# Will this change to a Trainium2 kernel pass its check?

The kernel runs 3 model parts in a row (gpt2xl, stablelm, starcoder3) on the 8 cores of one Trainium2 chip. It is written with Tile and Bass and kept as a source tree under src/, which a build step joins into one file. The check builds it, runs it in the instruction-level simulator with the race detector on, and compares the outputs with a reference. The source before the change passes.

## The change

~~~diff
--- a/src/gpt2xl/attention.py
+++ b/src/gpt2xl/attention.py
@@ -22,7 +22,7 @@
     turned = cx.arena.bank("tr", [128, u.j + 1, 128], BF16)
     for b in range(u.j + 1):
         mm.transpose(cx, turned[:, b, :], u.p[:, 128 * b : 128 * b + 128])
-    u.pt = cx.arena.tile("pt", [128, u.j + 1, 128], BF16, u.at % 3)
+    u.pt = cx.arena.tile("pt", [128, u.j + 1, 128], BF16, u.at % 2)
     evac.copy(cx, u.pt, turned)
 def values(cx, st, u):
     if u.h == 0:
--- a/src/gpt2xl/head24.py
+++ b/src/gpt2xl/head24.py
@@ -8,8 +8,10 @@
     cx.nc.gpsimd.memset(st.q24[64:128], 0.0)
     st.k24 = cx.arena.tile("k24", [128, 768], BF16)
     cx.nc.gpsimd.memset(st.k24[64:128], 0.0)
-    st.keys24 = cx.arena.tile("keys24", [96, 768], F32)
-    cx.nc.gpsimd.iota(st.keys24, [[16, 8], [128, 6], [1, 16]], base=0, channel_multiplier=0, allow_small_or_imprecise_dtypes=True)
+    keys = cx.arena.tile("keys24", [96, 768], F32)
+    cx.nc.gpsimd.iota(keys, [[16, 8], [128, 6], [1, 16]], base=0, channel_multiplier=0, allow_small_or_imprecise_dtypes=True)
+    st.mask24 = cx.arena.tile("mask24", [96, 768], BF16)
+    cx.nc.vector.tensor_scalar(st.mask24, keys, st.tok24, MASKED, ALU.is_gt, ALU.mult)
 def project(cx, st):
     w = st.w24
     acc = cx.arena.bank("acc", [96, 2, 64], F32)
@@ -20,8 +22,6 @@
     acc = cx.arena.bank("acc", [64, 96], F32)
     mm.accumulate(cx, acc, [(w[k][:, 0, :], st.hTo[:, k, :]) for k, _ in KP])
     qkv.scaled(cx, st.q24[0:64], acc, cx.vec("q24")[0:64])
-    st.mask24 = cx.arena.tile("mask24", [96, 768], BF16)
-    cx.nc.vector.tensor_scalar(st.mask24, st.keys24, st.tok24, MASKED, ALU.is_gt, ALU.mult)
     yield
 def attend(cx, st):
     nc, ident, kv = cx.nc, cx.consts.ident, cx.ex.boxes["kv24"]
--- a/src/gpt2xl/ln1.py
+++ b/src/gpt2xl/ln1.py
@@ -8,7 +8,7 @@
             t = st.x[j] = cx.arena.tile("xo", [96, D], BF16)
             cx.stream.load(t, [(t[OWN * i : OWN * i + OWN], x[cx.own(128 * i, OWN, OWN), :]) for i in range(TILES)], queues)
         else:
-            t = st.x[j] = cx.arena.tile("x", [128, D], BF16, j)
+            t = st.x[j] = cx.arena.tile("x", [128, D], BF16, j % 5)
             cx.stream.load(t, [(t, x[128 * j : 128 * j + 128, :])], queues)
 def start(cx, st):
     st.hT = cx.arena.tile("hT", [128, 13, 768], BF16)
@@ -22,7 +22,7 @@
     st.stats |= {j: (box[:, j, 0:1], box[:, j, 1:2]) for j in range(TILES)}
 def normalize(cx, st, js):
     for j in js:
-        n = st.n[j] = cx.arena.tile("no" if j == "own" else "n", list(st.x[j].shape), BF16, 0 if j == "own" else j % 4)
+        n = st.n[j] = cx.arena.tile("no" if j == "own" else "n", list(st.x[j].shape), BF16, 0 if j == "own" else j % 3)
         norms.normalize(cx, n, st.x[j], *st.stats[j], act=j in (1, 3, 5))
         yield
 def columns(cx, st, js, ring):
--- a/src/gpt2xl/plan.py
+++ b/src/gpt2xl/plan.py
@@ -3,29 +3,29 @@
 from src.common.context import BF16, F32
 from src.common.stream import Weights
 from src.gpt2xl.config import CHUNKS, D, FF_LOCAL, FF_OWN, LAST_HEAD, QKV, own_span, span
-LN2_PHASES = {"A": ("attn", "attn"), "B": ("ob", "mlpA")}
+LN2_PHASES = {"A": ("qkv", "qkv"), "B": ("ob", "dn")}
 REGIONS = [
-    Region("x", 3200, "ln1", "qkv", 6), Region("n", 3200, "ln1", "qkv", 4), Region("xo", 3200, "ln1", "qkv"), Region("no", 3200, "ln1", "qkv"),
+    Region("x", 3200, "ln1", "qkv", 5), Region("n", 3200, "ln1", "qkv", 3), Region("xo", 3200, "ln1", "qkv"), Region("no", 3200, "ln1", "qkv"),
     Region("hT", 19968, "ln1", "qkv"), Region("hTo", 2496, "ln1", "qkv"), Region("xbT", 4992, "ln1", "ob"),
     Region("w3", 14976, "ln1", "qkv"), Region("w2", 3328, "ln1", "qkv"), Region("w24", 4992, "ln1", "qkv"), Region("wo", 41600, "ln1", "ob"),
-    Region("wup", 19968, "ln1", "mlpB"), Region("wupL", 6656, "ln1", "mlpA"),
+    Region("wup", 19968, "ln1", "mlpB"), Region("wupL", 6656, "ln1", "dn"),
     Region("wdn", 19200, "attn", "l3c"), Region("wdnL", 6400, "attn", "l3c"),
     Region("qk", 1536, "ln1", "attn", 5), Region("v", 2304, "ln1", "attn"),
-    Region("p", 1536, "qkv", "attn", 3), Region("pt", 1536, "qkv", "attn", 3), Region("mixr", 384, "qkv", "attn", 2),
+    Region("p", 1536, "qkv", "attn", 3), Region("pt", 1536, "qkv", "attn", 2), Region("mixr", 384, "qkv", "attn", 2),
     Region("small", 32, "ln1", "l3c", 9),
-    Region("p24", 1536, "attn", "attn"), Region("pt24", 1536, "attn", "attn"),
+    Region("p24", 1536, "qkv", "qkv"), Region("pt24", 1536, "qkv", "qkv"),
     Region("kvr", 256, "qkv", "attn"), Region("q24", 192, "ln1", "attn"), Region("k24", 1536, "ln1", "attn"),
-    Region("mask24", 1536, "qkv", "attn"), Region("keys24", 3072, "ln1", "qkv"), Region("tok24", 4, "ln1", "qkv"),
-    Region("mixT", 2496, "ln1", "ob"), Region("h2o", 2496, "attn", "mlpA"),
-    Region("hidA", 3072, "mlpA", "mlpA"), Region("hidB", 6144, "mlpB", "l3c"), Region("hidL", 384, "attn", "l3c"),
-    Region("part", 4096, "mlpA", "l3c", 2), Region("xd", 4992, "attn", "l3c"),
-    Region("y0T", 2496, "mlpA", "l3c"), Region("y0r", 3200, "mlpA", "l3c"), Region("y0rB", 3200, "l3b", "l3c", 2),
+    Region("mask24", 1536, "ln1", "qkv"), Region("keys24", 3072, "ln1", "ln1"), Region("tok24", 4, "ln1", "ln1"),
+    Region("mixT", 2496, "ln1", "ob"), Region("h2o", 2496, "qkv", "dn"),
+    Region("hidA", 3072, "attn", "dn"), Region("hidB", 6144, "mlpB", "l3c"), Region("hidL", 384, "qkv", "l3c"),
+    Region("part", 4096, "dn", "l3c", 2), Region("xd", 4992, "qkv", "l3c"),
+    Region("y0T", 2496, "dn", "l3c"), Region("y0r", 3200, "dn", "l3c"), Region("y0rB", 3200, "l3b", "l3c", 2),
     Region("bv", 384, "ln1", "qkv"), Region("bkv", 256, "ln1", "qkv"),
     *(Region("ln2" + c + s, n * own_span(c)[1] * 13, *LN2_PHASES[c]) for c in CHUNKS for s, n in (("_x", 4), ("_t", 4), ("_sq", 2))),
     *(Region("ln2" + c + s, 4 * own_span(c)[1], *LN2_PHASES[c]) for c in CHUNKS for s in ("_mean", "_rstd", "_bits")),
 ]
-BOXES = {"stats1": ([128, 6, 2], "ln1", "qkv", F32), "kv24": ([96, 8, 128], "ln1", "attn"), "mix": ([128, 8, QKV], "ln1", "ob"), "h2A": ([128, 8, 13, 32], "ln1", "mlpA")}
-MIDDLE_BOXES = {"stats2": ([128, 2, 2], "ob", "l2n", F32), "h2B": ([128, 8, 13, 64], "ob", "mlpB"), **{f"part{j}": ([128, D], "ob", "mlpA") for j in (0, 1)},
+BOXES = {"stats1": ([128, 6, 2], "ln1", "qkv", F32), "kv24": ([96, 8, 128], "ln1", "attn"), "mix": ([128, 8, QKV], "ln1", "ob"), "h2A": ([128, 8, 13, 32], "ln1", "attn")}
+MIDDLE_BOXES = {"stats2": ([128, 2, 2], "ob", "l2n", F32), "h2B": ([128, 8, 13, 64], "ob", "mlpB"), **{f"part{j}": ([128, D], "ob", "dn") for j in (0, 1)},
                 "y0_0": ([128, D], "ob", "l3a"), "y0_1": ([128, D], "ob", "l2n")}
 LATE_BOXES = {f"part{j}": ([128, D], "l3a", "l3c") for j in range(2, 6)}
 PUSHES, MIDDLE_PUSHES, LATE_PUSHES = 1 + 1 + 6 + 1, 1 + 2 + 2 + 1, 8
--- a/src/schedule.py
+++ b/src/schedule.py
@@ -11,7 +11,7 @@
 from src.stablelm import down as down2, gate_up, norm as norm2, output as output2, plan as plan2
 from src.stablelm.config import D as D2
 from src.starcoder3 import cache, mix, norm as norm3, oproj as oproj3, plan as plan3, qkv as qkv3, scores
-PHASES = ["ln1", "qkv", "attn", "ob", "mlpA", "mlpB", "l2n", "l2a", "l2b", "l3a", "l3b", "l3c"]
+PHASES = ["ln1", "qkv", "attn", "ob", "dn", "mlpB", "l2n", "l2a", "l2b", "l3a", "l3b", "l3c"]
 RINGS = {"acc": [(0, 1), (1, 1)], "tr": [(2, 1)], "mix": [(3, 1)], "wide": [(4, 2), (6, 2)], "half": [(4, 1), (6, 1)],
          "quad": [(4, 1), (5, 1), (6, 1), (7, 1)], "odd": [(5, 1), (7, 1)], "triple": [(4, 3)], "pair": [(0, 2)]}
 BOXES2 = plan2.BOXES | plan3.EARLY_BOXES
@@ -56,11 +56,12 @@
         gathered1 = nc.dram_tensor("y1_gathered", [2, 128, D2], BF16)
         cx.ex.open(tiles(cx, plan.MIDDLE_BOXES), plan.MIDDLE_PUSHES)
         st.y0 = {j: cx.ex.boxes[f"y0_{j}"] if j < 2 else gathered[j - 2] for j in range(6)}
+        st.y0T = cx.arena.tile("y0T", [128, 13, 96], BF16)
+        run_stages(oproj.chunk(cx, st, "B"))
+        weave(chain(mlp_down.tile(cx, st, "A", 0), mlp_down.tile(cx, st, "A", 1)), ln2.chunk(cx, st, "B"))
+        run_stages(mlp_up.local(cx, st, "B"), mlp_down.finish(cx, st, "A", (0, 1)))
         plan2.down_loads(cx, st2)
-        weave(mlp_up.chunk(cx, st, "A"), (ln2.chunk(cx, st, "B"), 2))
-        st.y0T = cx.arena.tile("y0T", [128, 13, 96], BF16)
-        run_stages(mlp_down.tile(cx, st, "A", 0), mlp_down.tile(cx, st, "A", 1), mlp_up.local(cx, st, "B"))
-        weave(mlp_up.chunk(cx, st, "B"), mlp_down.finish(cx, st, "A", (0, 1)))
+        run_stages(mlp_up.chunk(cx, st, "B"))
         plan3.query_loads(cx, st3, after=st.y0[1])
         plan3.value_loads(cx, st3)
         cx.ex.open(tiles(cx, BOXES2), plan2.PUSHES + plan3.EARLY_PUSHES)
@@ -78,29 +79,27 @@
     ln1.statistics(cx, st)
     cx.vec.turn(cx, vectors[0])
     run_stages(ln1.normalize(cx, st, a), ln1.columns(cx, st, a, "quad"), qkv.third_head(cx, st))
-    weave(qkv.chunk(cx, st, a), (chain(ln1.normalize(cx, st, b), ln1.columns(cx, st, b, "odd")), 2))
-    second = chain(ln1.normalize(cx, st, c), ln1.columns(cx, st, c, "odd"), ln1.normalize(cx, st, ("own",)), ln1.columns(cx, st, "own", "odd"))
+    weave(qkv.chunk(cx, st, a), (chain(ln1.normalize(cx, st, ("own", *b)), ln1.columns(cx, st, "own", "odd"), ln1.columns(cx, st, b, "odd")), 2))
+    second = chain(head24.project(cx, st), ln1.normalize(cx, st, c), ln1.columns(cx, st, c, "odd"), ln1.residual(cx, st))
     weave(qkv.chunk(cx, st, b), (attention.tiles(cx, st, a), 2), (second, 2))
-    weave(qkv.chunk(cx, st, c), chain(head24.project(cx, st), ln1.residual(cx, st)), (attention.tiles(cx, st, b), 2))
-    plan.down_loads(cx, st)
-    plan2.gate_up_loads(cx, st2, (0, 1, 2, 3))
-    plan3.key_value_loads(cx, st3)
     for v in vectors[1:]:
         cx.vec.turn(cx, v)
     ln2.start(cx, st)
     mlp_up.start(cx, st)
-    weave(attention.tiles(cx, st, c), chain(head24.attend(cx, st), oproj.chunk(cx, st, "A")))
-    norm = ln2.chunk(cx, st, "A")
-    steps(norm, 3)
-    weave(norm, oproj.chunk(cx, st, "B"))
+    to_norm = chain(head24.attend(cx, st), oproj.chunk(cx, st, "A"), ln2.chunk(cx, st, "A"))
+    weave(qkv.chunk(cx, st, c), (attention.tiles(cx, st, b), 2), (to_norm, 2))
+    plan.down_loads(cx, st)
+    plan2.gate_up_loads(cx, st2, (0, 1, 2, 3))
+    plan3.key_value_loads(cx, st3)
     run_stages(mlp_up.local(cx, st, "A"))
+    weave(mlp_up.chunk(cx, st, "A"), (attention.tiles(cx, st, c), 2))
 def third_layer(cx, st, st2, st3):
     weave(norm3.run(cx, st3, st.y0[0]), mlp_down.tile(cx, st, "B", 2))
     run_stages(qkv3.run(cx, st3))
-    weave(norm3.residual(cx, st3), mlp_down.tile(cx, st, "B", 3))
-    weave(chain(scores.queries(cx, st3), scores.new_keys(cx, st3), scores.run(cx, st3)), mlp_down.tile(cx, st, "B", 4))
-    weave(mix.run(cx, st3), mlp_down.tile(cx, st, "B", 5))
-    run_stages(mlp_down.finish(cx, st, "B", (2, 3)), output2.run(cx, st2, st.rows["A"]), mlp_down.finish(cx, st, "B", (4, 5)))
+    run_stages(norm3.residual(cx, st3), output2.run(cx, st2, st.rows["A"]), mlp_down.tile(cx, st, "B", 3))
+    weave(chain(scores.queries(cx, st3), scores.new_keys(cx, st3), scores.run(cx, st3)), chain(mlp_down.tile(cx, st, "B", 4), mlp_down.tile(cx, st, "B", 5)))
+    weave(mix.run(cx, st3), mlp_down.finish(cx, st, "B", (2, 3)))
+    run_stages(mlp_down.finish(cx, st, "B", (4, 5)))
     run_stages(mix.columns(cx, st3), oproj3.run(cx, st3))
 def tiles(cx, boxes):
     return {n: cx.arena.tile("box_" + n, s, *(t or [BF16])) for n, (s, _, _, *t) in boxes.items()}
--- a/src/stablelm/plan.py
+++ b/src/stablelm/plan.py
@@ -5,7 +5,7 @@
 EIGHT = ("core_a", "core_b", "hbm")
 SHARDS = {"stablelm_w_gate": (None, EIGHT), "stablelm_w_up": (None, EIGHT), "stablelm_w_down": (EIGHT, None)}
 REGIONS = [
-    Region("wgu", 16 * WIDTH * 2, "attn", "l2a"), Region("wdn2", 6 * D * 2, "mlpA", "l2b"),
+    Region("wgu", 16 * WIDTH * 2, "attn", "l2a"), Region("wdn2", 6 * D * 2, "mlpB", "l2b"),
     Region("n2", 3200, "l2n", "l2n", 2), Region("h2T", 16 * 192 * 2, "l2n", "l2a"),
     Region("silu", 768, "l2a", "l2a", 2), Region("hid2", 6 * 256 * 2, "l2a", "l2b"),
     Region("y1T", 1024, "l3b", "l3c"), Region("y1r", 4096, "l3b", "l3c"),
~~~

## Review

The diff reorders src/schedule.py and moves several Region lifetimes in src/gpt2xl/plan.py. This look starts from the hunks of src/schedule.py: in what order do the stages, phases and loads stand before the change?

~~~text
$ cat -n src/schedule.py | sed -n '1,80p'
1	from contextlib import ExitStack
2	from types import SimpleNamespace
3	from src.common.arena import Arena, Region, dtype_bytes
4	from src.common.consts import Consts, Vectors
5	from src.common.context import BF16, Context
6	from src.common.exchange import Exchange
7	from src.common.stream import Stream
8	from src.common.weave import by_hand, chain, run as run_stages, steps, weave
9	from src.gpt2xl import attention, head24, ln1, ln2, mlp_down, mlp_up, oproj, plan, qkv
10	from src.gpt2xl.config import D, STEPS
11	from src.stablelm import down as down2, gate_up, norm as norm2, output as output2, plan as plan2
12	from src.stablelm.config import D as D2
13	from src.starcoder3 import cache, mix, norm as norm3, oproj as oproj3, plan as plan3, qkv as qkv3, scores
14	PHASES = ["ln1", "qkv", "attn", "ob", "mlpA", "mlpB", "l2n", "l2a", "l2b", "l3a", "l3b", "l3c"]
15	RINGS = {"acc": [(0, 1), (1, 1)], "tr": [(2, 1)], "mix": [(3, 1)], "wide": [(4, 2), (6, 2)], "half": [(4, 1), (6, 1)],
16	         "quad": [(4, 1), (5, 1), (6, 1), (7, 1)], "odd": [(5, 1), (7, 1)], "triple": [(4, 3)], "pair": [(0, 2)]}
17	BOXES2 = plan2.BOXES | plan3.EARLY_BOXES
18	BOXES3 = plan.LATE_BOXES | plan3.BOXES
19	ALL_BOXES = plan.BOXES | plan.MIDDLE_BOXES | BOXES2 | BOXES3
20	COMMON = [
21	    Region("ones", 256, "ln1", "l3c"), Region("ident", 256, "ln1", "l3c"), Region("causal", 256, "ln1", "attn"),
22	    Region("stack16", 32, "ln1", "l3c"), Region("stack8", 32, "ln1", "l3c"), *(Region(f"vec{i}", 256, "ln1", "l3c") for i in range(4)), *(Region(f"vec{i}_rows", 128, "ln1", "qkv") for i in range(4)),
23	    *(Region("ln_" + n, b, "ln1", "mlpB", 4) for n, b in (("stats", 128), ("mv", 8), ("bits", 4), ("var", 4), ("low", 4))),
24	]
25	def run(tc, ins, outs):
26	    cx = Context(tc, ins, outs)
27	    cx.core, cx.parts, cx.lows = tc.nc.partition_id(), 0, 0
28	    with ExitStack() as stack:
29	        boxes = [Region("box_" + n, shape_bytes(s, *t), a, b) for n, (s, a, b, *t) in ALL_BOXES.items()]
30	        cx.arena = Arena(tc, stack, COMMON + plan.REGIONS + plan2.REGIONS + plan3.REGIONS + boxes, PHASES, RINGS)
31	        cx.stream = Stream(cx)
32	        layers(cx)
33	def layers(cx):
34	    nc = cx.nc
35	    st, st2, st3 = SimpleNamespace(x={}, x2={}, hid={}, sums={}, mix={}, rows={}), SimpleNamespace(wgu=[], parts=[]), SimpleNamespace()
36	    ln1.load(cx, st, ("own",), ("sync", "scalar"))
37	    ln1.load(cx, st, (0, 1))
38	    cx.consts, cx.vec = Consts(cx), Vectors()
39	    vectors = [cx.vec.load(cx, "vec0", plan.early_vectors(cx), "scalar")]
40	    plan.small_loads(cx, st)
41	    plan.qkv_loads(cx, st)
42	    ln1.load(cx, st, (2, 3, 4, 5))
43	    plan.last_head_loads(cx, st)
44	    plan.o_loads(cx, st)
45	    plan.up_loads(cx, st)
46	    vectors += [cx.vec.load(cx, f"vec{i + 1}", v(cx), "sync") for i, v in enumerate((plan.late_vectors, plan2.vectors, plan3.vectors))]
47	    ln1.start(cx, st)
48	    cx.ex = Exchange(cx)
49	    cx.ex.open(tiles(cx, plan.BOXES), plan.PUSHES)
50	    qkv.start(cx, st)
51	    oproj.start(cx, st)
52	    head24.start(cx, st)
53	    with by_hand(cx):
54	        first_half(cx, st, st2, st3, vectors)
55	        gathered = nc.dram_tensor("y0_gathered", [4, 128, D], BF16)
56	        gathered1 = nc.dram_tensor("y1_gathered", [2, 128, D2], BF16)
57	        cx.ex.open(tiles(cx, plan.MIDDLE_BOXES), plan.MIDDLE_PUSHES)
58	        st.y0 = {j: cx.ex.boxes[f"y0_{j}"] if j < 2 else gathered[j - 2] for j in range(6)}
59	        plan2.down_loads(cx, st2)
60	        weave(mlp_up.chunk(cx, st, "A"), (ln2.chunk(cx, st, "B"), 2))
61	        st.y0T = cx.arena.tile("y0T", [128, 13, 96], BF16)
62	        run_stages(mlp_down.tile(cx, st, "A", 0), mlp_down.tile(cx, st, "A", 1), mlp_up.local(cx, st, "B"))
63	        weave(mlp_up.chunk(cx, st, "B"), mlp_down.finish(cx, st, "A", (0, 1)))
64	        plan3.query_loads(cx, st3, after=st.y0[1])
65	        plan3.value_loads(cx, st3)
66	        cx.ex.open(tiles(cx, BOXES2), plan2.PUSHES + plan3.EARLY_PUSHES)
67	        run_stages(norm2.run(cx, st2, st.y0), gate_up.run(cx, st2))
68	        plan3.key_loads(cx, st3)
69	        qkv3.rotation(cx, st3)
70	        cache.start(cx, st3)
71	        run_stages(down2.run(cx, st2, ("spec16", "spec8")), cache.run(cx, st3))
72	        plan3.o_loads(cx, st3, after=cx.ex.boxes["spec8"])
73	        cx.ex.open(tiles(cx, BOXES3) | {"y0_rest": gathered[:], "y1_gathered": gathered1[:]}, plan.LATE_PUSHES + plan2.LATE_PUSHES + plan3.PUSHES)
74	        third_layer(cx, st, st2, st3)
75	    cx.ex.close()
76	def first_half(cx, st, st2, st3, vectors):
77	    a, b, c = STEPS
78	    ln1.statistics(cx, st)
79	    cx.vec.turn(cx, vectors[0])
80	    run_stages(ln1.normalize(cx, st, a), ln1.columns(cx, st, a, "quad"), qkv.third_head(cx, st))
~~~

Lines 36-75 of src/schedule.py show the loads before by_hand and the old order of layers; they do not show where a phase begins, only the list in line 14. From the Arena and Region names of lines 3 and 30: where are regions, tiles and banks defined?

~~~text
$ grep -rnE 'class |def |priority|by_hand|\.phase' src/common
src/common/mm.py:1:def accumulate(cx, out, pairs, start=True, stop=True, **kw):
src/common/mm.py:5:def transpose(cx, out, in_):
src/common/down.py:3:def new_part(cx, width):
src/common/down.py:6:def partial_rows(cx, part, hid, kt, weights, width, cut):
src/common/down.py:12:def sum_in_columns(cx, out, first, boxes, stacks, columns):
src/common/down.py:20:def columns_to_rows(cx, out, x, columns):
src/common/arena.py:6:class Region:
src/common/arena.py:13:    def span(self):
src/common/arena.py:15:def place(regions, live, rank):
src/common/arena.py:28:def fit(regions, phases, tries=400):
src/common/arena.py:40:class Arena:
src/common/arena.py:41:    def __init__(self, tc, stack, regions, phases, rings):
src/common/arena.py:47:    def tile(self, name, shape, dtype, slot=0, at=0):
src/common/arena.py:56:    def bank(self, ring, shape, dtype):
src/common/arena.py:66:def dtype_bytes(dtype):
src/common/stream.py:4:class Stream:
src/common/stream.py:5:    def __init__(self, cx):
src/common/stream.py:8:    def load(self, tile, pieces, queues=("sync",), after=None, short=False):
src/common/stream.py:18:def short_runs(dst, src):
src/common/stream.py:25:def tiled(dst, src, n):
src/common/stream.py:29:class Weights:
src/common/stream.py:30:    def __init__(self, cx, region, shape, sources, rows, cuts=(), pad=True, after=None):
src/common/stream.py:46:    def __getitem__(self, k):
src/common/evac.py:2:def pick(cx, share=2):
src/common/evac.py:5:def copy(cx, out, in_, act=None):
src/common/evac.py:10:def affine(cx, out, in_, scale, bias, act=None):
src/common/evac.py:15:def shift(cx, out, in_, bias, act=None):
src/common/weave.py:3:def by_hand(cx):
src/common/weave.py:5:def chain(*stages):
src/common/weave.py:8:def steps(stage, n):
src/common/weave.py:11:def run(*stages):
src/common/weave.py:15:def weave(*stages):
src/common/consts.py:4:class Consts:
src/common/consts.py:5:    def __init__(self, cx):
src/common/consts.py:17:    def stacked(self, cx, name, a):
src/common/consts.py:22:class Vectors:
src/common/consts.py:23:    def __init__(self):
src/common/consts.py:25:    def load(self, cx, region, pieces, *queues):
src/common/consts.py:46:    def turn(self, cx, loaded):
src/common/consts.py:55:    def __call__(self, name, tile=0, count=1, rows=slice(0, 128)):
(59 lines in all)
~~~

The list places Region at line 6, fit at 28, tile at 47 and bank at 56 of src/common/arena.py. From those names: how does the placement use the lifetimes, and what makes a new tile wait for an older tile in the same slot or bytes?

~~~text
$ cat -n src/common/arena.py | sed -n '1,70p'
1	import random
2	from dataclasses import dataclass
3	PARTITION_BYTES = 212_480
4	BANK_BYTES = 2048
5	@dataclass(frozen=True)
6	class Region:
7	    name: str
8	    bytes: int
9	    first: str
10	    last: str
11	    slots: int = 1
12	    @property
13	    def span(self):
14	        return -(-self.bytes // 32) * 32 * self.slots
15	def place(regions, live, rank):
16	    placed, offsets, top = [], {}, 0
17	    for r in sorted(regions, key=rank):
18	        a, b = live[r.name]
19	        at = 0
20	        for lo, hi, first, last in placed:
21	            if first <= b and a <= last and lo < at + r.span:
22	                at = max(at, hi)
23	        offsets[r.name] = at
24	        top = max(top, at + r.span)
25	        placed.append((at, at + r.span, a, b))
26	        placed.sort()
27	    return offsets, top
28	def fit(regions, phases, tries=400):
29	    live = {r.name: (phases.index(r.first), phases.index(r.last)) for r in regions}
30	    best = None
31	    for seed in range(tries):
32	        shake = random.Random(seed)
33	        weight = {r.name: r.span * (1 + (seed > 0) * shake.uniform(-0.6, 0.6)) for r in regions}
34	        offsets, top = place(regions, live, lambda r: (-weight[r.name], r.name))
35	        if best is None or top < best[1]:
36	            best = offsets, top
37	        if top <= PARTITION_BYTES:
38	            return best
39	    raise AssertionError(f"SBUF plan needs {best[1]} bytes per partition")
40	class Arena:
41	    def __init__(self, tc, stack, regions, phases, rings):
42	        self.regions = {r.name: r for r in regions}
43	        self.offsets, self.top = fit(regions, phases)
44	        self.sbuf = stack.enter_context(tc.sbuf_pool(name="arena", bufs=1))
45	        self.psum = stack.enter_context(tc.psum_pool(name="banks", bufs=1))
46	        self.rings, self.turn, self.made = rings, dict.fromkeys(rings, 0), 0
47	    def tile(self, name, shape, dtype, slot=0, at=0):
48	        r = self.regions[name]
49	        size = dtype_bytes(dtype)
50	        for n in shape[1:]:
51	            size *= n
52	        assert at + size <= r.bytes and slot < r.slots, (name, shape, at + size, r.bytes)
53	        self.made += 1
54	        where = self.offsets[name] + slot * (r.span // r.slots) + at
55	        return self.sbuf.tile(list(shape), dtype, offset=where, name=f"{name}_{self.made}", tag=f"{name}_{self.made}")
56	    def bank(self, ring, shape, dtype):
57	        runs = self.rings[ring]
58	        first, count = runs[self.turn[ring] % len(runs)]
59	        self.turn[ring] += 1
60	        size = dtype_bytes(dtype)
61	        for n in shape[1:]:
62	            size *= n
63	        assert size <= count * BANK_BYTES, (ring, shape)
64	        self.made += 1
65	        return self.psum.tile(list(shape), dtype, offset=first * BANK_BYTES, name=f"{ring}_{self.made}", tag=f"{ring}_{self.made}")
66	def dtype_bytes(dtype):
67	    return 4 if "32" in str(dtype) else 2
~~~

The list from src/common also places by_hand, chain, steps, run and weave in src/common/weave.py, and its bodies were not shown. From the weave calls of the src/schedule.py hunks: what does each of these do with the pace of the stages?

~~~text
$ grep -rnE . src/common/weave.py
1:from concourse import mybir
2:ORDERED = {mybir.EngineType.PE, mybir.EngineType.Activation, mybir.EngineType.DVE}
3:def by_hand(cx):
4:    return cx.tc.manual_schedule(engines=ORDERED)
5:def chain(*stages):
6:    for s in stages:
7:        yield from s
8:def steps(stage, n):
9:    for _ in range(n):
10:        next(stage)
11:def run(*stages):
12:    for s in stages:
13:        for _ in s:
14:            pass
15:def weave(*stages):
16:    live = [s if isinstance(s, tuple) else (s, 1) for s in stages]
17:    while live:
18:        for s in list(live):
19:            for _ in range(s[1]):
20:                if next(s[0], live) is live:
21:                    live.remove(s)
22:                    break
~~~

Placement in src/common/arena.py lines 15-27 separates two regions only by their phases, and line 55 leaves waits between tiles to the library pool; weave.py advances stages in the order in which they are given. From the changed slots x (j % 5) and n (j % 3): which tiles are loaded, read and normalized when, and is x[5] made before x[0] is read?

~~~text
$ cat -n src/gpt2xl/ln1.py | sed -n '1,60p'
1	from src.common import evac, mm, norms
2	from src.common.context import BF16, F32
3	from src.gpt2xl.config import D, EPS, KT, OWN, PIECES, ROW_CHUNKS, TILES
4	def load(cx, st, tiles, queues=("sync",)):
5	    x = cx.ins["gpt2xl_x"]
6	    for j in tiles:
7	        if j == "own":
8	            t = st.x[j] = cx.arena.tile("xo", [96, D], BF16)
9	            cx.stream.load(t, [(t[OWN * i : OWN * i + OWN], x[cx.own(128 * i, OWN, OWN), :]) for i in range(TILES)], queues)
10	        else:
11	            t = st.x[j] = cx.arena.tile("x", [128, D], BF16, j)
12	            cx.stream.load(t, [(t, x[128 * j : 128 * j + 128, :])], queues)
13	def start(cx, st):
14	    st.hT = cx.arena.tile("hT", [128, 13, 768], BF16)
15	    st.hTo = cx.arena.tile("hTo", [128, 13, 96], BF16)
16	    for t in (st.hT, st.hTo):
17	        cx.nc.gpsimd.memset(t[64:128, 12], 0.0)
18	    st.n, st.stats = {}, {}
19	def statistics(cx, st):
20	    box = cx.ex.boxes["stats1"]
21	    st.stats["own"] = norms.share_row_stats(cx, st.x["own"], ROW_CHUNKS, EPS, box, 0)
22	    st.stats |= {j: (box[:, j, 0:1], box[:, j, 1:2]) for j in range(TILES)}
23	def normalize(cx, st, js):
24	    for j in js:
25	        n = st.n[j] = cx.arena.tile("no" if j == "own" else "n", list(st.x[j].shape), BF16, 0 if j == "own" else j % 4)
26	        norms.normalize(cx, n, st.x[j], *st.stats[j], act=j in (1, 3, 5))
27	        yield
28	def columns(cx, st, js, ring):
29	    gain, bias = (lambda k: cx.vec("g_a", k)), (lambda k: cx.vec("b_a", k))
30	    if js == "own":
31	        yield from norms.rows_to_columns(cx, st.hTo, [(st.n["own"], 0)], PIECES, gain, bias, ring)
32	    else:
33	        first = 128 * js[0]
34	        tiles = [(st.n[j], 128 * j - first) for j in js]
35	        yield from norms.rows_to_columns(cx, st.hT[:, :, first : first + 128 * len(js)], tiles, PIECES, gain, bias, ring)
36	def residual(cx, st):
37	    st.xbT = cx.arena.tile("xbT", [128, 13, 96], F32)
38	    for g in (0, 7):
39	        turned = cx.arena.bank("acc", [128, 7, 96], BF16)
40	        for k, first, rows in KT[g : g + 7]:
41	            mm.transpose(cx, turned[:rows, k - g, :], st.x["own"][:, first : first + rows])
42	        for k, first, rows in KT[g : g + 7]:
43	            evac.shift(cx, st.xbT[:rows, k, :], turned[:rows, k - g, :], cx.vec("b_o", k)[:rows], act=g == 0)
44	        yield
~~~

In src/common/arena.py line 55 each tile carries its own tag and an explicit offset, so the slot wait lies in the library. From that call of sbuf.tile with offset: where do the docs treat tiles whose offsets overlap?

~~~text
$ grep -rnE 'overlap|offset.*None|[Rr]eleased|use.after|manual_schedule' docs
(library or docs, not printed)
~~~

Lines 47-55 of src/common/arena.py show no phase check at a tile call, so a program order of src/schedule.py that departs from the lifetimes is not caught there. From the run_stages and weave calls in its hunks: what is the old order of the rest of first_half and of third_layer, lines 81-110?

~~~text
$ cat -n src/schedule.py | sed -n '76,115p'
76	def first_half(cx, st, st2, st3, vectors):
77	    a, b, c = STEPS
78	    ln1.statistics(cx, st)
79	    cx.vec.turn(cx, vectors[0])
80	    run_stages(ln1.normalize(cx, st, a), ln1.columns(cx, st, a, "quad"), qkv.third_head(cx, st))
81	    weave(qkv.chunk(cx, st, a), (chain(ln1.normalize(cx, st, b), ln1.columns(cx, st, b, "odd")), 2))
82	    second = chain(ln1.normalize(cx, st, c), ln1.columns(cx, st, c, "odd"), ln1.normalize(cx, st, ("own",)), ln1.columns(cx, st, "own", "odd"))
83	    weave(qkv.chunk(cx, st, b), (attention.tiles(cx, st, a), 2), (second, 2))
84	    weave(qkv.chunk(cx, st, c), chain(head24.project(cx, st), ln1.residual(cx, st)), (attention.tiles(cx, st, b), 2))
85	    plan.down_loads(cx, st)
86	    plan2.gate_up_loads(cx, st2, (0, 1, 2, 3))
87	    plan3.key_value_loads(cx, st3)
88	    for v in vectors[1:]:
89	        cx.vec.turn(cx, v)
90	    ln2.start(cx, st)
91	    mlp_up.start(cx, st)
92	    weave(attention.tiles(cx, st, c), chain(head24.attend(cx, st), oproj.chunk(cx, st, "A")))
93	    norm = ln2.chunk(cx, st, "A")
94	    steps(norm, 3)
95	    weave(norm, oproj.chunk(cx, st, "B"))
96	    run_stages(mlp_up.local(cx, st, "A"))
97	def third_layer(cx, st, st2, st3):
98	    weave(norm3.run(cx, st3, st.y0[0]), mlp_down.tile(cx, st, "B", 2))
99	    run_stages(qkv3.run(cx, st3))
100	    weave(norm3.residual(cx, st3), mlp_down.tile(cx, st, "B", 3))
101	    weave(chain(scores.queries(cx, st3), scores.new_keys(cx, st3), scores.run(cx, st3)), mlp_down.tile(cx, st, "B", 4))
102	    weave(mix.run(cx, st3), mlp_down.tile(cx, st, "B", 5))
103	    run_stages(mlp_down.finish(cx, st, "B", (2, 3)), output2.run(cx, st2, st.rows["A"]), mlp_down.finish(cx, st, "B", (4, 5)))
104	    run_stages(mix.columns(cx, st3), oproj3.run(cx, st3))
105	def tiles(cx, boxes):
106	    return {n: cx.arena.tile("box_" + n, s, *(t or [BF16])) for n, (s, _, _, *t) in boxes.items()}
107	def shape_bytes(shape, dtype=BF16):
108	    size = dtype_bytes(dtype)
109	    for n in shape[1:]:
110	        size *= n
111	    return size
~~~

ln1.py lines 6-12 and 23-27 with schedule.py lines 37, 42 and 80 show that x[5] is made and loaded before the normalize stages read x[0]; with j % 5 both take slot 0. The docs search pointed to 02-tile.md lines 48 and 184. From the offset argument in arena.py line 55: what does Tile do with an older tile used after a newer overlapping one is written?

~~~text
$ cat -n docs/trainium-docs/programming-models/02-tile.md | sed -n '44,68p'
(library or docs, not printed)
~~~

For SBUF and PSUM tiles placed with offset=, 02-tile.md line 48 says that the first write to a tile waits until every tile written before it on those bytes has been used for the last time, and line 62 that the compile ends in a deadlock if a single instruction has one tile as input and, as output, a second tile that shares bytes with it. The load of x[5] stands before by_hand (line 53), the use of x[0] inside it. From by_hand, where the docs search pointed to line 184: can an instruction before such a region wait for one inside it?

~~~text
$ cat -n docs/trainium-docs/programming-models/02-tile.md | sed -n '180,236p'
(library or docs, not printed)
~~~

02-tile.md lines 184, 202 and 206 do not treat that case by name. They say that the region itself adds no waits, that with engines= it keeps the written order on the listed engines (weave.py line 2: PE, Activation, DVE) and inside the region, and that the compile ends in a deadlock if an instruction there waits for a pool slot and nothing but a later instruction on its own engine would free that slot. From oproj.chunk, now woven with qkv.chunk in first_half: which banks does it hold across its yields?

~~~text
$ cat -n src/gpt2xl/oproj.py | sed -n '1,60p'
1	from src.common import evac, mm
2	from src.common.context import ALU, BF16, F32
3	from src.gpt2xl.config import KP, KT, mix_place, own_span
4	def start(cx, st):
5	    st.mixT = cx.arena.tile("mixT", [128, 13, 96], BF16)
6	    cx.nc.gpsimd.memset(st.mixT[64:128, 12, :], 0.0)
7	def split_rows(op, *aps):
8	    op(*(a[:, 0:12] for a in aps))
9	    op(*(a[0:64, 12:13] for a in aps))
10	def chunk(cx, st, name):
11	    nc, (o, n) = cx.nc, own_span(name)
12	    own = slice(o, o + n)
13	    base = mix_place(o // 16)
14	    rows = cx.ex.boxes["mix"][base : base + n].rearrange("p r c -> p (r c)")
15	    turned = cx.arena.bank("tr", [128, 12, n], BF16)
16	    for k in range(12):
17	        mm.transpose(cx, turned[:, k, :], rows[:, 128 * k : 128 * k + 128])
18	    evac.copy(cx, st.mixT[:, 0:12, own], turned)
19	    yield
20	    y = cx.arena.bank("acc" if n == 32 else "wide", [128, 13, n], F32)
21	    for m, first, width in KT:
22	        mm.accumulate(cx, y[:width, m, :], [(st.wo[k][:, first : first + width], st.mixT[:, k, own]) for k, _ in KP])
23	        if m % 3 == 2:
24	            yield
25	    x = st.x2[name] = cx.arena.tile("ln2" + name + "_x", [128, 13, n], F32)
26	    nc.vector.memset(x[64:128, 12:13, :], 0.0)
27	    split_rows(lambda a, b, c: nc.vector.tensor_tensor(a, b, c, ALU.add), x, y, st.xbT[:, :, own])
28	    yield
~~~

The other side of the new weave(qkv.chunk(cx, st, c), attention.tiles(cx, st, b), to_norm) is qkv.chunk. From qkv.chunk in that hunk: which ring does each of its banks come from, and where does it yield while a bank is still unfinished?

~~~text
$ cat -n src/gpt2xl/qkv.py | sed -n '1,60p'
1	from src.common import evac, mm
2	from src.common.context import ALU, BF16, F32
3	from src.gpt2xl.config import KP, QKV
4	def start(cx, st):
5	    nc = cx.nc
6	    st.q01, st.q2, *st.k = (cx.arena.tile("qk", [128, 768], BF16, i) for i in range(5))
7	    for t, rows in ((st.q2, slice(64, 128)), (st.k[0], slice(64, 128)), (st.k[1], slice(0, 64)), (st.k[2], slice(64, 128))):
8	        nc.gpsimd.memset(t[rows], 0.0)
9	    st.v = cx.arena.tile("v", [128, 6, QKV], BF16)
10	    st.w2 = cx.arena.tile("w2", [128, 13, 128], BF16)
11	def third_head(cx, st):
12	    for lo, w in zip((0, 6), st.w3.tiles):
13	        n = w.shape[1]
14	        cx.nc.vector.tensor_copy(st.w2[:, lo : lo + n].rearrange("p k (i e) -> p k i e", i=2), w[:, :, 0:2, 128:192])
15	    yield
16	def scaled(cx, out, in_, bias):
17	    cx.nc.vector.tensor_scalar(out, in_, bias, 0.125, ALU.add, ALU.mult)
18	def chunk(cx, st, js):
19	    first, count = 128 * js[0], 128 * len(js)
20	    cols, w, v = slice(first, first + count), st.w3, cx.vec
21	    lhs = {"q01": lambda k: w[k][:, 0, 0:128], "k01": lambda k: w[k][:, 1, 0:128], "q2": lambda k: st.w2[:, k, :]}
22	    for m, at in lhs.items():
23	        acc = cx.arena.bank("acc", [128, count], F32)
24	        mm.accumulate(cx, acc, [(at(k), st.hT[:, k, cols]) for k, _ in KP])
25	        if m == "q01":
26	            scaled(cx, st.q01[:, cols], acc, v("q01"))
27	        elif m == "k01":
28	            for h, rows in enumerate((slice(0, 64), slice(64, 128))):
29	                evac.shift(cx, st.k[h][rows, cols], acc[rows], v("k01")[rows], act=True)
30	        else:
31	            scaled(cx, st.q2[0:64, cols], acc[0:64], v("q2")[0:64])
32	            evac.shift(cx, st.k[2][0:64, cols], acc[64:128], v("q2")[64:128], act=True)
33	        yield
34	    for j in js:
35	        acc = cx.arena.bank("acc", [128, QKV], F32)
36	        mm.accumulate(cx, acc, [(st.hT[:, k, 128 * j : 128 * j + 128], w[k][:, 2, :]) for k, _ in KP])
37	        cx.nc.vector.tensor_tensor(st.v[:, j, :], acc, st.bv, ALU.add)
38	        yield
39	def head(st, h):
40	    return (st.q2 if h == 2 else st.q01), st.k[h]
~~~

oproj.py line 20 takes "acc" for n == 32 and holds y over the yields of line 24 until line 27; qkv.py lines 23 and 35 take an "acc" bank per step, and schedule.py line 15 gives that ring two banks. A collision depends on when y starts. From head24.attend, first in to_norm: how many steps and which banks does it take before oproj.chunk?

~~~text
$ cat -n src/gpt2xl/head24.py | sed -n '1,80p'
1	from src.common import evac, mm, softmax
2	from src.common.consts import MASKED
3	from src.common.context import ALU, BF16, F32
4	from src.gpt2xl import qkv
5	from src.gpt2xl.config import KP
6	def start(cx, st):
7	    st.q24 = cx.arena.tile("q24", [128, 96], BF16)
8	    cx.nc.gpsimd.memset(st.q24[64:128], 0.0)
9	    st.k24 = cx.arena.tile("k24", [128, 768], BF16)
10	    cx.nc.gpsimd.memset(st.k24[64:128], 0.0)
11	    st.keys24 = cx.arena.tile("keys24", [96, 768], F32)
12	    cx.nc.gpsimd.iota(st.keys24, [[16, 8], [128, 6], [1, 16]], base=0, channel_multiplier=0, allow_small_or_imprecise_dtypes=True)
13	def project(cx, st):
14	    w = st.w24
15	    acc = cx.arena.bank("acc", [96, 2, 64], F32)
16	    mm.accumulate(cx, acc, [(st.hTo[:, k, :], w[k][:, 1:3, :]) for k, _ in KP])
17	    rows = cx.arena.tile("kvr", [96, 2, 64], BF16)
18	    cx.nc.vector.tensor_tensor(rows, acc, st.bkv, ALU.add)
19	    cx.ex.gather_side(cx.ex.boxes["kv24"], rows.rearrange("p i c -> p (i c)"))
20	    acc = cx.arena.bank("acc", [64, 96], F32)
21	    mm.accumulate(cx, acc, [(w[k][:, 0, :], st.hTo[:, k, :]) for k, _ in KP])
22	    qkv.scaled(cx, st.q24[0:64], acc, cx.vec("q24")[0:64])
23	    st.mask24 = cx.arena.tile("mask24", [96, 768], BF16)
24	    cx.nc.vector.tensor_scalar(st.mask24, st.keys24, st.tok24, MASKED, ALU.is_gt, ALU.mult)
25	    yield
26	def attend(cx, st):
27	    nc, ident, kv = cx.nc, cx.consts.ident, cx.ex.boxes["kv24"]
28	    keys = st.k24
29	    turned = cx.arena.bank("tr", [64, 8, 96], BF16)
30	    for r in range(8):
31	        mm.transpose(cx, turned[:, r, :], kv[:, r, 0:64])
32	    evac.copy(cx, keys[0:64], turned.rearrange("e r t -> e (r t)"))
33	    yield
34	    s = cx.arena.bank("pair", [96, 768], F32)
35	    for lo, hi in ((0, 512), (512, 768)):
36	        nc.tensor.matmul(s[:, lo:hi], st.q24, keys[:, lo:hi], start=True, stop=False)
37	        nc.tensor.matmul(s[:, lo:hi], ident[:96, :96], st.mask24[:, lo:hi], start=False, stop=True)
38	    p = cx.arena.tile("p24", [96, 768], BF16)
39	    sums, low = (cx.arena.tile("small", [96, 1], F32, i) for i in (7, 8))
40	    softmax.exponentials(cx, p, sums, s, 1.0, low)
41	    nc.vector.reciprocal(sums, sums)
42	    nc.vector.tensor_scalar_mul(p, p, sums)
43	    yield
44	    pt = cx.arena.tile("pt24", [96, 8, 96], BF16)
45	    turned = cx.arena.bank("tr", [96, 8, 96], BF16)
46	    for r in range(8):
47	        mm.transpose(cx, turned[:, r, :], p[:, 96 * r : 96 * r + 96])
48	    evac.copy(cx, pt, turned)
49	    yield
50	    mix = cx.arena.bank("acc", [64, 96], F32)
51	    mm.accumulate(cx, mix, [(kv[:, r, 64:128], pt[:, r, :]) for r in range(8)])
52	    evac.copy(cx, st.mixT[0:64, 12, :], mix)
53	    yield
~~~

head24.py lines 26-53 show four steps, with "tr", "pair", "tr" and "acc" banks, each finished inside its step, so oproj.chunk A begins at the fifth step of to_norm. With two steps per round, its bank y is open when qkv.chunk c takes its fifth bank. The length of c and the banks of attention.tiles were not read. Does the check stop on this cycle?

## Verdict

1. The change weaves qkv.chunk c (one step per round, first) with attention.tiles b and to_norm (two steps). Before, oproj.chunk A ran after qkv.chunk c had finished.
2. Ring "acc" has banks 0 and 1 in turn (schedule.py:15, arena.py:56-59). qkv.chunk takes one per step (qkv.py:23, 35): 3 + 2 = 5 steps if c has two tiles, which is likely (STEPS was not read).
3. head24.attend takes 4 steps (head24.py:33, 43, 49, 53), rounds 1-2. oproj.chunk A transposes at step 5, takes y from "acc" at step 6 (round 3), and yields after m = 2, 5, 8, 11 (oproj.py:20-24). Its last matmul and the DVE add are in step 10, round 5.
4. After y, qkv.chunk takes the other bank in round 4 and the bank of y in round 5, ahead of steps 9 and 10.
5. That first write waits for the last use of y (02-tile.md:48). PE keeps written order (weave.py:2-4), and the remaining matmuls of y stand behind it, so the wait is a cycle.
6. x[5] on x[0] (j % 5) makes a DMA wait on SP, which is not ordered; whether other loads then block was not settled. n with j % 3 likely holds.
7. Open: the pt slots, the moved region lifetimes, LN2 and third_layer, and the rings of attention.tiles, which likely avoid "acc". The cycle weighs most.

Forecast: deadlock.

## The check

~~~text
tile_stack_gpt2xl_stablelm_starcoder3.py: 37 modules, 1255 lines
E   concourse.bass_interp.DeadlockException: Deadlock detected!
E   Tile wgu_207_1404 (needed by I-3932, InstRemoteWaitInc from src/common/stream.py:13) is waiting for a slot of tag 'wgu_207' (without tag= or offset=, a tile's tag is its name) of pool 'arena' (bufs=1); live tiles on the bytes of that tag's free slots: w3_13_169, w3_14_176.
E   Tile wq3_306_2308 (needed by I-3967, InstRemoteWaitInc from src/common/stream.py:13) is waiting for a slot of tag 'wq3_306' (without tag= or offset=, a tile's tag is its name) of pool 'arena' (bufs=1); live tiles on the bytes of that tag's free slots: wo_20_218.
E   Tile wq3_307_2314 (needed by I-3972, InstRemoteWaitInc from src/common/stream.py:13) is waiting for a slot of tag 'wq3_307' (without tag= or offset=, a tile's tag is its name) of pool 'arena' (bufs=1); live tiles on the bytes of that tag's free slots: wo_20_218, wo_21_226.
E   Tile v3_308_2320 (needed by I-3977, InstRemoteWaitInc from src/common/stream.py:13) is waiting for a slot of tag 'v3_308' (without tag= or offset=, a tile's tag is its name) of pool 'arena' (bufs=1); live tiles on the bytes of that tag's free slots: wo_21_226, wo_22_234.
E   Tile v3_309_2321 (needed by I-3982, InstRemoteWaitInc from src/common/stream.py:13) is waiting for a slot of tag 'v3_309' (without tag= or offset=, a tile's tag is its name) of pool 'arena' (bufs=1); live tiles on the bytes of that tag's free slots: wo_22_234.
E   Tile v3_310_2322 (needed by I-3987, InstRemoteWaitInc from src/common/stream.py:13) is waiting for a slot of tag 'v3_310' (without tag= or offset=, a tile's tag is its name) of pool 'arena' (bufs=1); live tiles on the bytes of that tag's free slots: wo_22_234.
E   Tile v3_311_2323 (needed by I-3992, InstRemoteWaitInc from src/common/stream.py:13) is waiting for a slot of tag 'v3_311' (without tag= or offset=, a tile's tag is its name) of pool 'arena' (bufs=1); live tiles on the bytes of that tag's free slots: wo_22_234, wo_23_242.
E   Tile v3_312_2324 (needed by I-3997, InstRemoteWaitInc from src/common/stream.py:13) is waiting for a slot of tag 'v3_312' (without tag= or offset=, a tile's tag is its name) of pool 'arena' (bufs=1); live tiles on the bytes of that tag's free slots: wo_23_242.
E   Tile v3_313_2325 (needed by I-4002, InstRemoteWaitInc from src/common/stream.py:13) is waiting for a slot of tag 'v3_313' (without tag= or offset=, a tile's tag is its name) of pool 'arena' (bufs=1); live tiles on the bytes of that tag's free slots: wo_23_242.
E   Tile wgu_208_1412 (needed by I-3937, InstRemoteWaitInc from src/common/stream.py:13) is waiting for a slot of tag 'wgu_208' (without tag= or offset=, a tile's tag is its name) of pool 'arena' (bufs=1); live tiles on the bytes of that tag's free slots: hT_30_312, w3_14_176.
E   Tile wgu_209_1420 (needed by I-3942, InstRemoteWaitInc from src/common/stream.py:13) is waiting for a slot of tag 'wgu_209' (without tag= or offset=, a tile's tag is its name) of pool 'arena' (bufs=1); live tiles on the bytes of that tag's free slots: hT_30_312.
E   Tile acc_191_1227 (needed by I-1228, InstMatmult from src/common/mm.py:4) is waiting for a slot of tag 'acc_191' (without tag= or offset=, a tile's tag is its name) of pool 'banks' (bufs=1); live tiles on the bytes of that tag's free slots: acc_184_1071.
E   If tiles on the same bytes must be live at the same time, give one of them other bytes, for example with offset= or a larger ring window.
Core 0 deadlocked waiting for tile slot wgu_207_1404 (space=SB, bytes=1507328, tag=Some("wgu_207_arena_102")) in I-3932
Core 0 deadlocked waiting for tile slot wq3_306_2308 (space=SB, bytes=1179648, tag=Some("wq3_306_arena_102")) in I-3967
Core 0 deadlocked waiting for tile slot wq3_307_2314 (space=SB, bytes=1179648, tag=Some("wq3_307_arena_102")) in I-3972
Core 0 deadlocked waiting for tile slot v3_308_2320 (space=SB, bytes=360448, tag=Some("v3_308_arena_102")) in I-3977
Core 0 deadlocked waiting for tile slot v3_309_2321 (space=SB, bytes=360448, tag=Some("v3_309_arena_102")) in I-3982
Core 0 deadlocked waiting for tile slot v3_310_2322 (space=SB, bytes=360448, tag=Some("v3_310_arena_102")) in I-3987
Core 0 deadlocked waiting for tile slot v3_311_2323 (space=SB, bytes=360448, tag=Some("v3_311_arena_102")) in I-3992
Core 0 deadlocked waiting for tile slot v3_312_2324 (space=SB, bytes=360448, tag=Some("v3_312_arena_102")) in I-3997
Core 0 deadlocked waiting for tile slot v3_313_2325 (space=SB, bytes=360448, tag=Some("v3_313_arena_102")) in I-4002
Core 0 deadlocked waiting for tile slot wgu_208_1412 (space=SB, bytes=1507328, tag=Some("wgu_208_arena_102")) in I-3937
Core 0 deadlocked waiting for tile slot wgu_209_1420 (space=SB, bytes=1507328, tag=Some("wgu_209_arena_102")) in I-3942
Core 0 deadlocked waiting for tile slot acc_191_1227 (space=PSUM, bytes=262144, tag=Some("acc_191_banks_105")) in I-1228
(cores stuck: [0]; every core's waits and its program are in check.log)
1 failed
~~~

## Finding the cause

acc_191, first written from mm.py:4, waits for acc_184, and loads wait on tiles behind it, such as w3. The message names both as ring "acc" but not their makers. From arena.bank in the hunks' modules: which steps of src/gpt2xl take a bank, from which ring, and who could meet y?

~~~text
$ grep -rnE 'arena\.bank|^STEPS|^CHUNKS|rows_to_columns' src
src/starcoder3/mix.py:5:    mix = cx.arena.bank("mix", [128, PAIRS, GROUP], F32)
src/starcoder3/mix.py:8:        turned = cx.arena.bank("wide", [128, BLOCKS, rows], BF16)
src/starcoder3/mix.py:13:        last = cx.arena.bank("tr", [1, rows], BF16)
src/starcoder3/mix.py:25:    turned = cx.arena.bank("tr", [24, 3, HEAD], BF16)
src/starcoder3/mix.py:34:    turned = cx.arena.bank("tr", [128, 3, 8, 24], BF16)
src/starcoder3/norm.py:7:    x = cx.arena.bank("acc", [128, 16, TOKENS], F32)
src/starcoder3/norm.py:19:    turned = cx.arena.bank("wide", [TOKENS, Y1], BF16)
src/starcoder3/cache.py:9:        turned = cx.arena.bank("wide", [128, BLOCKS, 128], BF16)
src/starcoder3/scores.py:5:    turned = cx.arena.bank("tr", [128, 3, 24], BF16)
src/starcoder3/scores.py:16:    acc = cx.arena.bank("tr", [128, PAIRS], F32)
src/starcoder3/scores.py:22:    acc = cx.arena.bank("tr", [128, PAIRS], F32)
src/starcoder3/scores.py:30:        s = cx.arena.bank("triple", [128, KEYS], F32)
src/starcoder3/qkv.py:14:    acc = cx.arena.bank("mix", [128, 4, TOKENS], F32)
src/starcoder3/qkv.py:24:    turned = cx.arena.bank("acc", [TOKENS, 448], F32)
src/starcoder3/oproj.py:6:    acc = cx.arena.bank("mix", [128, 3, TOKENS], F32)
src/starcoder3/oproj.py:14:    turned = cx.arena.bank("acc", [TOKENS, 3, HEAD], F32)
src/common/down.py:8:        acc = cx.arena.bank("acc", [128, cut], F32)
src/common/down.py:22:    turned = cx.arena.bank("wide", [n, out.shape[1]], BF16)
src/common/consts.py:49:        turned = cx.arena.bank("tr", [128, n // 2], F32)
src/common/norms.py:34:def rows_to_columns(cx, out, tiles, pieces, gain, bias, ring, reuse=()):
src/common/norms.py:41:        turned = cx.arena.bank(ring, [128, len(ks), tokens], BF16)
src/common/norms.py:63:    total = arena.bank("acc", [128, n], F32)
src/common/norms.py:72:    var = arena.bank("acc", [128, n], F32)
src/gpt2xl/config.py:8:STEPS = ((0, 1), (2, 3), (4, 5))
src/gpt2xl/config.py:9:CHUNKS = {"A": (0, 1), "B": (2, 3, 4, 5)}
src/gpt2xl/head24.py:17:    acc = cx.arena.bank("acc", [96, 2, 64], F32)
src/gpt2xl/head24.py:22:    acc = cx.arena.bank("acc", [64, 96], F32)
src/gpt2xl/head24.py:29:    turned = cx.arena.bank("tr", [64, 8, 96], BF16)
src/gpt2xl/head24.py:34:    s = cx.arena.bank("pair", [96, 768], F32)
src/gpt2xl/head24.py:45:    turned = cx.arena.bank("tr", [96, 8, 96], BF16)
src/gpt2xl/head24.py:50:    mix = cx.arena.bank("acc", [64, 96], F32)
src/gpt2xl/attention.py:11:    u.s = cx.arena.bank("wide" if u.n > 512 else "half", [128, u.n], F32)
src/gpt2xl/attention.py:22:    turned = cx.arena.bank("tr", [128, u.j + 1, 128], BF16)
src/gpt2xl/attention.py:29:        st.mix[u.j] = cx.arena.bank("mix", [128, HEADS_OWN, HEAD], F32)
src/gpt2xl/mlp_down.py:15:    y = cx.arena.bank("acc" if n <= 32 else "wide", [128, 13, n], F32)
src/gpt2xl/mlp_up.py:12:        acc = cx.arena.bank("acc", [128, 8, n], F32)
src/gpt2xl/mlp_up.py:21:        acc = cx.arena.bank("acc", [128, n], F32)
src/gpt2xl/qkv.py:23:        acc = cx.arena.bank("acc", [128, count], F32)
src/gpt2xl/qkv.py:35:        acc = cx.arena.bank("acc", [128, QKV], F32)
src/gpt2xl/ln1.py:31:        yield from norms.rows_to_columns(cx, st.hTo, [(st.n["own"], 0)], PIECES, gain, bias, ring)
(47 lines in all)
~~~

This look follows from attention.tiles(cx, st, b), woven between qkv.chunk and to_norm in the changed first_half. At which steps does attention take banks, and does any of its banks stay open across a yield?

~~~text
$ cat -n src/gpt2xl/attention.py | sed -n '1,75p'
1	from src.common import evac, mm, softmax
2	from src.common.context import ALU, BF16, F32
3	from src.gpt2xl import qkv
4	from src.gpt2xl.config import HEAD, HEADS_OWN, OWN, QKV, mix_place
5	class Unit:
6	    def __init__(self, j, h, at):
7	        self.j, self.h, self.at, self.n = j, h, at, 128 * (j + 1)
8	def scores(cx, st, u):
9	    q, k = qkv.head(st, u.h)
10	    rows = slice(128 * u.j, 128 * u.j + 128)
11	    u.s = cx.arena.bank("wide" if u.n > 512 else "half", [128, u.n], F32)
12	    for lo in range(0, u.n, 512):
13	        hi = min(lo + 512, u.n)
14	        cx.nc.tensor.matmul(u.s[:, lo:hi], q[:, rows], k[:, lo:hi], start=True, stop=True)
15	    cx.nc.tensor.matmul(u.s[:, u.n - 128 :], cx.consts.ident, cx.consts.causal, start=False, stop=True, skip_group_check=True)
16	    if u.h == 0:
17	        st.sums[u.j] = cx.arena.tile("small", [128, HEADS_OWN], F32, u.j % 2)
18	    u.p = cx.arena.tile("p", [128, u.n], BF16, u.at % 3)
19	    low = cx.arena.tile("small", [128, 1], F32, 2 + u.at % 3)
20	    softmax.exponentials(cx, u.p, st.sums[u.j][:, u.h : u.h + 1], u.s, 1.0, low)
21	def turn(cx, st, u):
22	    turned = cx.arena.bank("tr", [128, u.j + 1, 128], BF16)
23	    for b in range(u.j + 1):
24	        mm.transpose(cx, turned[:, b, :], u.p[:, 128 * b : 128 * b + 128])
25	    u.pt = cx.arena.tile("pt", [128, u.j + 1, 128], BF16, u.at % 2)
26	    evac.copy(cx, u.pt, turned)
27	def values(cx, st, u):
28	    if u.h == 0:
29	        st.mix[u.j] = cx.arena.bank("mix", [128, HEADS_OWN, HEAD], F32)
30	    cols = slice(HEAD * u.h, HEAD * u.h + HEAD)
31	    mm.accumulate(cx, st.mix[u.j][:, u.h, :], [(u.pt[:, b, :], st.v[:, b, cols]) for b in range(u.j + 1)])
32	    if u.h == HEADS_OWN - 1:
33	        inv = cx.arena.tile("small", [128, HEADS_OWN], F32, 5 + u.j % 2)
34	        cx.nc.vector.reciprocal(inv, st.sums[u.j])
35	        out = cx.arena.tile("mixr", [128, HEADS_OWN, HEAD], BF16, u.j % 2)
36	        cx.nc.vector.tensor_tensor(out, st.mix[u.j], inv.unsqueeze(2).to_broadcast([128, HEADS_OWN, HEAD]), ALU.mult)
37	        box = cx.ex.boxes["mix"][mix_place(u.j) : mix_place(u.j) + OWN]
38	        cx.ex.scatter_side(box, out.rearrange("p h e -> p (h e)"))
39	def tiles(cx, st, js):
40	    units = [Unit(j, h, HEADS_OWN * j + h) for j in js for h in range(HEADS_OWN)]
41	    for i in range(len(units) + 3):
42	        if i < len(units):
43	            scores(cx, st, units[i])
44	        if 2 <= i < len(units) + 2:
45	            turn(cx, st, units[i - 2])
46	        if i >= 3:
47	            values(cx, st, units[i - 3])
48	        yield
~~~

This look follows from ln2.chunk(cx, st, "A"), last in to_norm, whose first step there is the eleventh, in round 6, after the nine steps of attention.tiles b have ended in round 5. Which banks and tiles does ln2 take, and where does it yield?

~~~text
$ cat -n src/gpt2xl/ln2.py | sed -n '1,70p'
1	from src.common import norms
2	from src.common.context import ALU, BF16, F32
3	from src.gpt2xl.config import D, EPS, KT, own_span
4	def start(cx, st):
5	    st.xd = cx.arena.tile("xd", [128, 13, 96], F32)
6	    st.h2o = cx.arena.tile("h2o", [128, 13 * 96], BF16)
7	def own(st, name):
8	    o, n = own_span(name)
9	    return st.h2o[:, 13 * o : 13 * (o + n)].rearrange("p (k c) -> p k c", k=13)
10	def chunk(cx, st, name):
11	    o, n = own_span(name)
12	    x = st.x2[name]
13	    b = cx.vec("b_down", 0, 13).unsqueeze(2).to_broadcast([128, 13, n])
14	    cx.nc.vector.tensor_tensor(st.xd[:, :, o : o + n], x, b, ALU.add)
15	    tiles = [(k, r) for k, _, r in KT]
16	    yield from norms.columns(cx, own(st, name), x, x, tiles, D, EPS, cx.vec("g_m", 0, 13), cx.vec("b_m", 0, 13), "ln2" + name)
17	    cx.ex.gather_side(cx.ex.boxes["h2" + name].rearrange("p r k c -> p r (k c)"), st.h2o[:, 13 * o : 13 * (o + n)])
18	    yield
~~~

config.py lines 8-9 give c two tiles, so qkv.chunk has five steps; y of oproj.py:20 is open in rounds 3-5 as "acc". attention.py:11 shows "half" for tiles 2 and 3, banks 4 and 6; neither it nor ln2.py takes "acc" or "odd" itself. From the moved scatter and gather calls: does each push have its own semaphore and wait?

~~~text
$ cat -n src/common/exchange.py | sed -n '1,80p'
1	from src.common.context import CORES
2	class Exchange:
3	    def __init__(self, cx):
4	        self.cx, self.boxes, self.opened, self.used = cx, {}, None, 0
5	    def open(self, boxes, pushes):
6	        self.close()
7	        self.boxes.update(boxes)
8	        self.opened = self.cx.tc.collective(replica_groups=[list(range(CORES))], shared_outs=list(boxes.values()), sems=pushes)
9	        self.cc, self.used = self.opened.__enter__(), 0
10	    def close(self):
11	        if self.opened:
12	            self.opened.__exit__(None, None, None)
13	    def push(self, dst, src, pattern, mode, **sizes):
14	        sem = self.cc.sems[self.used]
15	        self.used += 1
16	        inc = self.cc.remote_dma_broadcast_einops(dst, src, remote_sem=sem, sizes=sizes or None, **{mode: pattern})
17	        self.cc.wait_inc(sem, inc, acquire=[dst])
18	    def scatter_rows(self, dst, src):
19	        self.push(dst, src, "R (S a) c -> S (R a) c", "rearrange", S=CORES, a=src.shape[0] // CORES)
20	    def scatter_side(self, dst, src):
21	        self.push(dst, src, "R (S a) c -> S a R c", "rearrange", S=CORES, a=src.shape[0] // CORES)
22	    def gather_rows(self, dst, src):
23	        self.push(dst, src, "R a c -> S (R a) c", "repeat")
24	    def gather_side(self, dst, src):
25	        self.push(dst, src, "R a c -> S a R c", "repeat")
~~~

This look follows from mlp_down.finish and mlp_down.tile in the hunks of src/schedule.py, where several of their calls have moved into or out of a weave. Which bank does y take?

~~~text
$ cat -n src/gpt2xl/mlp_down.py | sed -n '1,60p'
1	from src.common import down, norms
2	from src.common.context import ALU, BF16, F32, ktiles
3	from src.gpt2xl.config import CHUNKS, D, DOWN_CUT, FF_OWN, KT, OWN, own_span
4	from src.gpt2xl.oproj import split_rows
5	from src.stablelm import config as stablelm
6	def tile(cx, st, name, j):
7	    at = 128 * (j - CHUNKS[name][0])
8	    hid = st.hid[name]
9	    part = down.new_part(cx, D)
10	    yield from down.partial_rows(cx, part, lambda k, r: hid[:r, k, at : at + 128], ktiles(FF_OWN), st.wdn, D, DOWN_CUT)
11	    cx.ex.scatter_rows(cx.ex.boxes[f"part{j}"], part)
12	def finish(cx, st, name, js):
13	    nc, o, n = cx.nc, OWN * js[0], OWN * len(js)
14	    own = slice(o, o + n)
15	    y = cx.arena.bank("acc" if n <= 32 else "wide", [128, 13, n], F32)
16	    local = lambda m: [(st.wdnL[i][:, 128 * m : 128 * m + w], st.hidL[:, i, own], slice(0, w)) for i in range(2) for w in [KT[m][2]]]
17	    boxes = [(cx.ex.boxes[f"part{j}"], OWN * i) for i, j in enumerate(js)]
18	    down.sum_in_columns(cx, y, local, boxes, [cx.consts.stack16] * len(js), KT)
19	    split_rows(lambda a, b, c: nc.vector.tensor_tensor(a, b, c, ALU.add), st.y0T[:, :, own], y, st.xd[:, :, own])
20	    yield
21	    rows = st.rows[name] = cx.arena.tile("y0r" if name == "A" else "y0rB", [n, D], BF16, 0 if name == "A" else js[0] // 2 - 1)
22	    down.columns_to_rows(cx, rows, st.y0T[:, :, own], KT)
23	    for i, j in enumerate(js):
24	        box = st.y0[j]
25	        cx.ex.gather_rows(box, rows[OWN * i : OWN * i + OWN])
26	        cx.nc.sync.dma_start(cx.outs[0][128 * j : 128 * j + 128, :], box)
27	    if name == "A":
28	        norms.share_row_stats(cx, rows, stablelm.ROW_CHUNKS, stablelm.EPS, cx.ex.boxes["stats2"], 1)
29	    yield
~~~

This look follows from mlp_up.chunk(cx, st, "A"), now woven with attention.tiles c, whose tiles 4 and 5 take "wide" by attention.py line 11. Which tiles and "acc" banks does it take, and does a bank stay open across a yield?

~~~text
$ cat -n src/gpt2xl/mlp_up.py | sed -n '1,50p'
1	from src.common import mm
2	from src.common.context import ACT, BF16, F32
3	from src.gpt2xl import ln2
4	from src.gpt2xl.config import KP, OWN, own_span, span
5	def start(cx, st):
6	    st.hidL = cx.arena.tile("hidL", [128, 2, 96], BF16)
7	def chunk(cx, st, name):
8	    count, n = span(name)[1], own_span(name)[1]
9	    box = cx.ex.boxes["h2" + name]
10	    st.hid[name] = cx.arena.tile("hid" + name, [128, 6, count], BF16)
11	    for m in range(6):
12	        acc = cx.arena.bank("acc", [128, 8, n], F32)
13	        mm.accumulate(cx, acc, [(st.wup[k][:, 128 * m : 128 * m + 128], box[:, :, k, :]) for k, _ in KP])
14	        out = st.hid[name][:, m, :].rearrange("p (j r a) -> p r j a", r=8, a=OWN)
15	        cx.nc.scalar.activation(out, acc.rearrange("p r (j a) -> p r j a", a=OWN), ACT.Gelu_apprx_tanh, bias=cx.vec("b_up", m))
16	        yield
17	def local(cx, st, name):
18	    o, n = own_span(name)
19	    h = ln2.own(st, name)
20	    for m in range(2):
21	        acc = cx.arena.bank("acc", [128, n], F32)
22	        mm.accumulate(cx, acc, [(st.wupL[k][:, 128 * m : 128 * m + 128], h[:, k, :]) for k, _ in KP])
23	        cx.nc.scalar.activation(st.hidL[:, m, o : o + n], acc, ACT.Gelu_apprx_tanh, bias=cx.vec("b_upL", m))
24	        yield
~~~

The search showed norms.py lines 63 and 72 taking "acc" banks; ln2.chunk in to_norm reaches norms.columns by ln2.py line 16. Do these banks stay open across a yield, and which tiles does it take?

~~~text
$ cat -n src/common/norms.py | sed -n '30,100p'
30	        cx.nc.vector.scalar_tensor_tensor(low, mean, -1.0, rstd, ALU.mult, ALU.mult)
31	        cx.nc.scalar.activation(out, x, ACT.Identity, bias=low, scale=rstd)
32	    else:
33	        cx.nc.vector.tensor_scalar(out, x, mean, rstd, ALU.subtract, ALU.mult)
34	def rows_to_columns(cx, out, tiles, pieces, gain, bias, ring, reuse=()):
35	    tokens = sum(t.shape[0] for t, _ in tiles)
36	    group = min(max(1, 1024 // tokens), -(-len(pieces) // 2))
37	    twins = dict(reuse)
38	    plain = [k for k in range(len(pieces)) if k not in twins.values()]
39	    for g in range(0, len(plain), group):
40	        ks = plain[g : g + group]
41	        turned = cx.arena.bank(ring, [128, len(ks), tokens], BF16)
42	        for i, k in enumerate(ks):
43	            for col, n, base in pieces[k]:
44	                for tile, first in tiles:
45	                    mm.transpose(cx, turned[base : base + n, i, first : first + tile.shape[0]], tile[:, col : col + n])
46	        act = evac.pick(cx)
47	        for i, k in enumerate(ks):
48	            high = max(base + n for _, n, base in pieces[k])
49	            for k2 in (k, twins.get(k)):
50	                if k2 is not None:
51	                    r = slice(0, high)
52	                    evac.affine(cx, out[r, k2, :], turned[r, i, :], gain(k2)[r], bias(k2)[r], act)
53	        yield
54	def columns(cx, out, x, c, tiles, width, eps, gain, bias, names):
55	    nc, arena, ones = cx.nc, cx.arena, cx.consts.ones
56	    kx, n = x.shape[1], x.shape[2]
57	    parts = [x]
58	    if x.dtype == F32:
59	        parts = [arena.tile(names + "_t", [128, kx, n], BF16, at=at) for at in (0, 2 * kx * n)]
60	        nc.scalar.activation(parts[0], x, ACT.Copy)
61	        nc.vector.tensor_tensor(parts[1], x, parts[0], ALU.subtract)
62	        yield
63	    total = arena.bank("acc", [128, n], F32)
64	    mm.accumulate(cx, total, [(ones[:r, :], part[:r, k, :]) for part in parts for k, r in tiles])
65	    mean = arena.tile(names + "_mean", [128, n], F32)
66	    nc.vector.tensor_scalar(mean, total, 1.0 / width, None, ALU.mult)
67	    yield
68	    nc.vector.tensor_tensor(c, x, mean.unsqueeze(1).to_broadcast([128, kx, n]), ALU.subtract)
69	    square = arena.tile(names + "_sq", [128, kx, n], BF16)
70	    nc.scalar.activation(square, c, ACT.Square)
71	    yield
72	    var = arena.bank("acc", [128, n], F32)
73	    mm.accumulate(cx, var, [(ones[:r, :], square[:r, k, :]) for k, r in tiles])
74	    nc.vector.tensor_scalar(mean, var, 1.0 / width, eps, ALU.mult, ALU.add)
75	    rstd = arena.tile(names + "_rstd", [128, n], F32)
76	    yield
77	    rsqrt(cx, rstd, mean, names + "_bits")
78	    yield
79	    nc.vector.tensor_tensor(c, c, rstd.unsqueeze(1).to_broadcast([128, kx, n]), ALU.mult)
80	    at = 0
81	    while at < len(tiles):
82	        m = min(kx, len(tiles) - at)
83	        shape = [128, m, n]
84	        g, b = (v[:, at : at + m].unsqueeze(2).to_broadcast(shape) for v in (gain, bias))
85	        scaled = arena.tile(names + "_t", shape, F32)
86	        nc.vector.tensor_tensor(scaled, c[:, :m, :], g, ALU.mult)
87	        nc.vector.tensor_tensor(out[:, at : at + m, :], scaled, b, ALU.add)
88	        at += m
89	        yield
~~~

exchange.py lines 13-17 give each push its own semaphore and wait; mlp_down.py line 15, mlp_up.py lines 12 and 21 and norms.py lines 63 and 72 finish each "acc" bank within its step, mlp_down's as far as line 18 goes. So among the "acc" banks read here, y of oproj.py line 20 is the one held over steps. Does y in the "odd" ring end the cycle?

The message says that acc_191, first written by a matmul from mm.py:4, waits for acc_184, still live. oproj.chunk A takes y from "acc" (oproj.py:20) and holds it over the yields of line 24 until the add in line 27. The change weaves it, two steps per round after four steps of head24.attend, with qkv.chunk c, one step per round and first. y opens in round 3 and closes in round 5. The qkv.chunk accumulators of rounds 4 and 5 take the other bank and then the bank of y, so the fifth waits for y, while the last matmuls of y stand behind it on PE. The loads named wait for bytes on which other tiles are still live, among them w3, which the blocked qkv work still reads. The line that set it off is weave(qkv.chunk(cx, st, c), ..., (to_norm, 2)) in src/schedule.py.

~~~diff
--- a/src/gpt2xl/oproj.py
+++ b/src/gpt2xl/oproj.py
@@ -17,7 +17,7 @@
         mm.transpose(cx, turned[:, k, :], rows[:, 128 * k : 128 * k + 128])
     evac.copy(cx, st.mixT[:, 0:12, own], turned)
     yield
-    y = cx.arena.bank("acc" if n == 32 else "wide", [128, 13, n], F32)
+    y = cx.arena.bank("odd" if n == 32 else "wide", [128, 13, n], F32)
     for m, first, width in KT:
         mm.accumulate(cx, y[:width, m, :], [(st.wo[k][:, first : first + width], st.mixT[:, k, own]) for k, _ in KP])
         if m % 3 == 2:
~~~

The build likely completes and the check likely passes: y then lies in bank 5 or 7, while attention.tiles b uses "half" (4 and 6), "tr" and "mix", and qkv.chunk c uses "acc". The waits for w3, hT and wo should go with the cycle. The regions moved in plan.py remain the main doubt.

~~~text
tile_stack_gpt2xl_stablelm_starcoder3.py: 37 modules, 1255 lines
Relative error of output 0 in the simulator: 3.837e-03
Relative error of output 1 in the simulator: 5.463e-03
Relative error of output 2 in the simulator: 6.047e-03
1 passed
~~~

## Why

In the changed src/schedule.py, first_half weaves qkv.chunk c with to_norm. There oproj.chunk A takes y from ring "acc", which has two banks, and keeps it open over the yields of src/gpt2xl/oproj.py line 24. By the count of steps, the fifth accumulator of qkv.chunk c falls on the bank of y, ahead on PE of the last matmuls of y. Tile's scheduler stopped the build: acc_191 waited for the live acc_184. The message does not name their makers; the match rests on the count. With y of chunk A in ring "odd" and nothing else changed, the check passed.

In these runs, y held over yields failed where a woven stage's turn in the same ring came back to its bank, and held where no woven stage took that bank meanwhile.

Read before the verdict: src/schedule.py:1-80, src/common/arena.py:1-70, src/gpt2xl/ln1.py:1-60, src/schedule.py:76-115, docs/trainium-docs/programming-models/02-tile.md:44-68, docs/trainium-docs/programming-models/02-tile.md:180-236, src/gpt2xl/oproj.py:1-60, src/gpt2xl/qkv.py:1-60, src/gpt2xl/head24.py:1-80.
